# Will this change to a Trainium2 kernel pass its check?

The kernel runs 3 model parts in a row (lintf, moonenc, read2) on the 8 cores of one Trainium2 chip. It is written with Tile and Bass and kept as a source tree under src/, which a build step joins into one file. The check builds it, runs it in the instruction-level simulator with the race detector on, and compares the outputs with a reference. The source before the change passes.

## The change

~~~diff
--- a/src/common/arena.py
+++ b/src/common/arena.py
@@ -3,11 +3,11 @@
 SIZE = {BF: 2, F32: 4}
 REGIONS = {
     "const": (0, 6400),
-    "mail": (6400, 2048),
-    "moon": (8448, 63232),
-    "table": (71680, 55296),
-    "flip": (126976, 55296),
-    "live": (182272, 30560),
+    "mail": (6400, 3136),
+    "moon": (9536, 63232),
+    "table": (72768, 55296),
+    "flip": (128064, 55296),
+    "live": (183360, 29472),
 }
 TOTAL = 212832
 BANKS = 8
--- a/src/common/norms.py
+++ b/src/common/norms.py
@@ -32,14 +32,17 @@
     nc.vector.scalar_tensor_tensor(
         t.shift[:rows, n:n + 1], t.mv[:rows, n, 0:1], -1.0, t.root[:rows, n:n + 1], op0=Alu.mult, op1=Alu.mult
     ).then_inc(k.shift, 1)
-def scale(k, n, h, x, rows, pool=False):
+def scale(k, n, h, x, rows, engine):
     nc, t = k.nc, k.norm
     root, minus = t.root[:rows, n:n + 1], t.shift[:rows, n:n + 1]
-    (nc.gpsimd if pool else nc.scalar).wait_ge(k.shift, n + 1)
-    if pool:
-        nc.gpsimd.tensor_scalar(h, x, root, minus, op0=Alu.mult, op1=Alu.add).then_inc(k.scaled, 1)
+    if engine is nc.vector:
+        engine.drain()
     else:
-        nc.scalar.activation(h, x, Act.Identity, bias=minus, scale=root).then_inc(k.scaled, 1)
+        engine.wait_ge(k.shift, n + 1)
+    if engine is nc.scalar:
+        engine.activation(h, x, Act.Identity, bias=minus, scale=root).then_inc(k.scaled, 1)
+    else:
+        engine.tensor_scalar(h, x, root, minus, op0=Alu.mult, op1=Alu.add).then_inc(k.scaled, 1)
 def finish(k, done, count, *tensors):
     t = k.norm
     done[(k.stat, count)] = [t.st, t.mv, t.root, t.power, *tensors]
--- a/src/common/warm.py
+++ b/src/common/warm.py
@@ -1,9 +1,9 @@
 from src.common.core import whole
-def inline(k, bank, count):
+def inline(k, bank, count, blocks=4):
     ident = k.const.ident
-    wide = ident[:].rearrange("p (o n) -> p o n", o=1).to_broadcast([128, 4, 128])
+    wide = ident[:].rearrange("p (o n) -> p o n", o=1).to_broadcast([128, blocks, 128])
     for _ in range(count):
-        put = k.nc.tensor.matmul(k.banks[bank][:].rearrange("p (o n) -> p o n", o=4), ident[:], wide, start=True, stop=True)
+        put = k.nc.tensor.matmul(k.banks[bank][:, :128 * blocks].rearrange("p (o n) -> p o n", o=blocks), ident[:], wide, start=True, stop=True)
     return put
 def run(k, bank, count):
     done = {}
--- a/src/lintf/finish.py
+++ b/src/lintf/finish.py
@@ -16,8 +16,8 @@
     with k.tc.tile_critical(name="lintf_finish", done=done):
         half(k, t, 0, done)
         k.nc.tensor.nop().then_inc(k.pace, 1)
-        k.nc.vector.drain()
-        k.nc.vector.tensor_copy(x[:], t.y0[0][:, :416]).then_inc(k.e0, 1)
+        k.nc.scalar.wait_ge(k.mm_d, 1)
+        k.nc.scalar.copy(x[:], t.y0[0][:, :416]).then_inc(k.e0, 1)
         done[(k.e0, 1)] = [t.y0[0], x]
         whole(done)
 def second(k, t):
--- a/src/lintf/norm1.py
+++ b/src/lintf/norm1.py
@@ -7,7 +7,7 @@
         norms.shift(k, i - 1, 128)
         if i >= 4:
             k.nc.gpsimd.wait_ge(k.flip, i - 3)
-        norms.scale(k, i - 1, t.h[:, (i - 1) % 3, :], t.x[i - 1][:], 128, pool=True)
+        norms.scale(k, i - 1, t.h[:, (i - 1) % 3, :], t.x[i - 1][:], 128, k.nc.gpsimd)
 def flip(k, t, i):
     k.nc.tensor.wait_ge(k.scaled, i + 1)
     if i >= 4:
--- a/src/lintf/outproj.py
+++ b/src/lintf/outproj.py
@@ -21,7 +21,7 @@
     nc, n = k.nc, k.norm
     norms.gather(k, 0, 2, OWN, EPS)
     norms.shift(k, 0, OWN)
-    norms.scale(k, 0, t.h2[:, :512], t.res[:, :512], OWN)
+    norms.scale(k, 0, t.h2[:, :512], t.res[:, :512], OWN, nc.scalar)
     nc.vector.drain()
     nc.vector.tensor_scalar(t.h2[:, 512:], t.res[:, 512:], n.root[:OWN, 0:1], n.shift[:OWN, 0:1],
                             op0=Alu.mult, op1=Alu.add).then_inc(k.e0, 1)
--- a/src/lintf/plan.py
+++ b/src/lintf/plan.py
@@ -24,10 +24,10 @@
         ("mix", "live", 13856, (128, 6, 128), BF),
         ("mixT", "mail", 0, (128, 8, 6, 16), BF),
         ("mixA", "live", 16928, (128, 8, 96), BF),
-        ("res", "live", 24640, (96, 1024), F32),
+        ("res", "live", 24448, (96, 1024), F32),
         *((f"h2T{c}", "mail", 768 * c, (128, 4, 96), BF) for c in range(2)),
-        ("xr", "live", 18496, (96, 1024), BF),
-        ("h2", "live", 20544, (96, 1024), BF),
+        ("xr", "live", 18304, (96, 1024), BF),
+        ("h2", "live", 20352, (96, 1024), BF),
         *((f"y0_{c}", "flip", 16384 + 1024 * c, (96, 512), BF) for c in range(2)),
     ])
     t.x = [getattr(t, f"x{i}") for i in range(6)]
--- a/src/moonenc/enter.py
+++ b/src/moonenc/enter.py
@@ -50,10 +50,10 @@
     k.nc.gpsimd.memset(t.hd_q[:, :, HEAD:AUG], 0.0).then_inc(k.e0, 1)
     k.nc.gpsimd.wait_ge(k.mm, 3)
     k.nc.gpsimd.memset(t.qM[:], 0.0).then_inc(k.e1, 1)
-def run(k, t, l):
+def run(k, t, l, rows):
     nc, done, c, b = k.nc, {}, k.const, k.banks
     with k.tc.tile_critical(name=f"moon_enter{l}", done=done):
-        norm.run(k, t, "moonenc_g_a", l, 0, 0, 0)
+        norm.run(k, t, rows[:, :WIDTH], "moonenc_g_a", l, 0, 0, 0, 14)
         clear(k, t)
         norm.ready(k, 0, 0)
         for n in range(3):
@@ -68,7 +68,7 @@
         rest(k, t, 1)
         flip(k, t, 1)
         keep_queries(k, t)
-        norms.finish(k, done, 1, t.x)
+        norms.finish(k, done, 1, rows)
         done[(k.flip, 4)] = [t.h, t.hd_k, t.hd_q, c.ident, b[3], b[4], b[5], b[6], b[7]]
         done[(k.flip_a, 1)] = [b[7]]
         done[(k.flip_a, 2)] = [t.kT, b[3]]
--- a/src/moonenc/layer.py
+++ b/src/moonenc/layer.py
@@ -2,9 +2,9 @@
 from src.common.core import BF
 from src.moonenc import enter
 from src.moonenc import attend as second
-def enter_and_share(k, t, l):
+def enter_and_share(k, t, l, rows):
     with exchange.open_(k, 3, t.kA, t.vA) as cc:
-        enter.run(k, t, l)
+        enter.run(k, t, l, rows)
         keys = exchange.gather(cc, 0, t.kA[:], t.kT[:], "R p k t -> S p R k t")
         values = 0
         for i in range(6):
--- a/src/moonenc/mlp.py
+++ b/src/moonenc/mlp.py
@@ -17,7 +17,7 @@
                            Act.Gelu_apprx_tanh).then_inc(k.mm_a, 1)
 def run(k, t, l):
     nc = k.nc
-    norm.run(k, t, "moonenc_g_m", l, 6, 5, 1)
+    norm.run(k, t, t.x[:], "moonenc_g_m", l, 6, 5, 1, 9)
     norm.ready(k, 5, 1)
     nc.scalar.preload_act_table(Act.Gelu_apprx_tanh)
     for g in range(3):
--- a/src/moonenc/norm.py
+++ b/src/moonenc/norm.py
@@ -1,14 +1,13 @@
 from src.common import constants, flips, norms, warm
 from src.moonenc.config import EPS, KP, KT, OWN
-WARM = 9
 BANKS = (7, 5)
-def run(k, t, gain, l, flipped, left_a, left_d):
+def run(k, t, x, gain, l, flipped, left_a, left_d, idle):
     nc = k.nc
     gains = constants.column(k, gain, 4 * l)
-    norms.stats(k, 0, t.x[:], OWN, EPS)
+    norms.stats(k, 0, x, OWN, EPS)
     norms.shift(k, 0, OWN)
-    norms.scale(k, 0, t.h[:], t.x[:], OWN)
-    warm.inline(k, 6, WARM)
+    norms.scale(k, 0, t.h[:], x, OWN, nc.vector)
+    warm.inline(k, 6, idle)
     nc.tensor.wait_ge(k.scaled, 1)
     for g in range(2):
         nc.tensor.wait_ge((k.flip_a, k.flip_d)[g], (left_a, left_d)[g])
--- a/src/moonenc/plan.py
+++ b/src/moonenc/plan.py
@@ -21,15 +21,15 @@
         ("inv", "live", 13344, (96, 8), F32),
         ("qT", "live", 13376, (128, 8, 96), BF),
         ("h", "live", 14912, (96, 416), BF),
-        ("hT", "live", 16064, (128, 4, 96), BF),
+        ("hT", "live", 15872, (128, 4, 96), BF),
         ("qM", "live", 14912, (128, 8, 96), BF),
-        ("x", "live", 16832, (96, 416), F32),
-        ("turn", "live", 18496, (96, 4, 8, 16, 2), F32),
-        ("kB", "live", 18496, (128, 4, 6, 128), BF),
-        ("gT", "live", 18496, (128, 13, 96), BF),
-        ("pT", "live", 24640, (128, 8, 3, 96), BF),
-        ("tab", "live", 29248, (96, 2, 16, 2), F32),
-        ("raw", "live", 29504, (96, 2, 16), BF),
+        ("x", "live", 16640, (96, 416), F32),
+        ("turn", "live", 18304, (96, 4, 8, 16, 2), F32),
+        ("kB", "live", 18304, (128, 4, 6, 128), BF),
+        ("gT", "live", 18304, (128, 13, 96), BF),
+        ("pT", "live", 24448, (128, 8, 3, 96), BF),
+        ("tab", "live", 29056, (96, 2, 16, 2), F32),
+        ("raw", "live", 29312, (96, 2, 16), BF),
         ("mix", "live", 0, (96, 416), BF),
         ("mT", "live", 832, (KP, 4, 96), BF),
         ("y1", "live", 14912, (96, 416), BF),
--- a/src/moonenc/scores.py
+++ b/src/moonenc/scores.py
@@ -1,10 +1,12 @@
-from src.common import flips
+from src.common import flips, warm
 from src.common.core import Alu, AX
 from src.moonenc.config import HEAD, OWN, PAD
 def multiply(k, t, n):
     p, u, half = n // 4, n % 2, n // 2 % 2
     if n >= 3:
         k.nc.tensor.wait_ge(k.score_d, n - 2)
+    if n % 2 == 0:
+        warm.inline(k, n % 3, 1, blocks=3)
     out = k.banks[n % 3][:OWN, :384].rearrange("p (r t) -> p r t", r=4)
     k.nc.tensor.matmul(out, t.qT[:, 2 * p + u, :], t.kA[:, 4 * half:4 * half + 4, p, :], start=True, stop=True).then_inc(k.score, 1)
     if n == 8:
--- a/src/read2/plan.py
+++ b/src/read2/plan.py
@@ -17,20 +17,20 @@
         ("hid", "moon", 21760, (128, 192), BF),
         ("hidT", "moon", 22144, (96, 2, 128), BF),
         ("xT", "mail", 1664, (128, 5, 16), BF),
-        ("xA", "moon", 22816, (128, 8, 5, 16), BF),
+        ("xA", "mail", 1856, (128, 8, 5, 16), BF),
         ("xK", "moon", 24096, (128, 5, 128), BF),
         ("sq", "moon", 25376, (128, 5, 128), BF),
         ("yT", "mail", 0, (128, 8, 5, 16), BF),
-        ("yA", "moon", 27936, (128, 8, 5, 16), BF),
+        ("yA", "mail", 1856, (128, 8, 5, 16), BF),
         ("z", "moon", 29216, (128, 5, 16), F32),
-        ("zT", "mail", 1824, (128, 5, 16), BF),
-        ("hA", "moon", 29696, (128, 8, 5, 16), BF),
+        ("zT", "mail", 1664, (128, 5, 16), BF),
+        ("hA", "mail", 1856, (128, 8, 5, 16), BF),
         ("hf", "moon", 30976, (128, 6, 128), BF),
         ("mx", "moon", 32512, (128, GROUPS), F32),
         ("sums", "moon", 32576, (128, GROUPS), F32),
         ("neg", "moon", 32640, (128, 4), F32),
         ("alpha", "moon", 32672, (128, 4), F32),
-        ("st", "mail", 1984, (128, 2), F32),
+        ("st", "mail", 1824, (128, 2), F32),
         ("sA", "moon", 32736, (128, 8, 2), F32),
         ("wt", "moon", 32800, (128, 8), F32),
         ("all", "moon", 32832, (128, 8), F32),
--- a/src/schedule.py
+++ b/src/schedule.py
@@ -38,13 +38,13 @@
     moonenc_prepare.run(k, mt)
     lintf.finish(k, lt, mt.x)
     n = weights.run("load_table4", n, tables[4:], pace=3)
-    moonenc.enter_and_share(k, mt, 0)
+    moonenc.enter_and_share(k, mt, 0, lt.y0[0])
     lintf.rest(k, lt)
     y0 = lintf.keep_rows(k, lt)
     table.run(k, rt, 3)
     moonenc.attend(k, mt, 0)
     n = weights.run("load_moon1", n, moonenc_plan.mlp_loads(mt, ins, 1) + tables[:2] + moonenc_plan.qkvo_loads(mt, ins, 1), pace=4)
-    moonenc.enter_and_share(k, mt, 1)
+    moonenc.enter_and_share(k, mt, 1, mt.x)
     table.run(k, rt, 4)
     table.run(k, rt, 5)
     moonenc.attend(k, mt, 1)
~~~

## Review

The diff passes lt.y0[0] to moonenc.enter_and_share in src/schedule.py, enlarges the mail region and shifts the moon, table, flip and live regions behind it. This read of src/schedule.py around that hunk asks in which order the lintf, moonenc, table and read2 steps are issued, and which tile plans are made where.

~~~text
$ cat -n src/schedule.py | sed -n '1,70p'
1	from src.common import constants, core, exchange, norms, stream, warm
2	from src.lintf import layer as lintf
3	from src.lintf import plan as lintf_plan
4	from src.moonenc import layer as moonenc
5	from src.moonenc import plan as moonenc_plan
6	from src.moonenc import prepare as moonenc_prepare
7	from src.read2 import layer as read2
8	from src.read2 import plan as read2_plan
9	from src.read2 import table
10	def run(tc, ins, outs):
11	    k = core.Core(tc)
12	    k.const, k.norm = constants.place(k), norms.place(k)
13	    lt, mt, rt = lintf_plan.place(k), moonenc_plan.place(k), read2_plan.place(k)
14	    with tc.manual_schedule():
15	        program(k, lt, mt, rt, ins, outs)
16	    k.close()
17	def program(k, lt, mt, rt, ins, outs):
18	    weights = stream.Stream(k)
19	    tables = read2_plan.table_loads(rt, ins)
20	    weights.vectors("load_vectors", constants.early_loads(k.const, ins))
21	    n = weights.run("load_first", 0, lintf_plan.first_loads(lt, ins), queues=2)
22	    pid = k.nc.sync.partition_id()
23	    norms.prepare(k)
24	    constants.prepare(k)
25	    n = weights.run("load_lintf", n, lintf_plan.later_loads(lt, ins) + moonenc_plan.qkvo_loads(mt, ins, 0))
26	    small = lintf_plan.own_loads(lt, ins, pid) + constants.late_loads(k.const, ins) + moonenc_plan.angle_loads(mt, ins, pid)
27	    n = weights.run("load_small", n, small)
28	    lintf.attend_and_share(k, lt)
29	    warm.run(k, 3, 9)
30	    constants.turn_late(k)
31	    lintf.project_and_share(k, lt)
32	    warm.run(k, 4, 20)
33	    up, dn = moonenc_plan.mlp_loads(mt, ins, 0)[:2], moonenc_plan.mlp_loads(mt, ins, 0)[2:]
34	    n = weights.run("load_moon0", n, up, pace=1)
35	    n = weights.run("load_table2", n, dn + tables[2:4], pace=2)
36	    lintf.expand_and_share(k, lt)
37	    table.run(k, rt, 2)
38	    moonenc_prepare.run(k, mt)
39	    lintf.finish(k, lt, mt.x)
40	    n = weights.run("load_table4", n, tables[4:], pace=3)
41	    moonenc.enter_and_share(k, mt, 0)
42	    lintf.rest(k, lt)
43	    y0 = lintf.keep_rows(k, lt)
44	    table.run(k, rt, 3)
45	    moonenc.attend(k, mt, 0)
46	    n = weights.run("load_moon1", n, moonenc_plan.mlp_loads(mt, ins, 1) + tables[:2] + moonenc_plan.qkvo_loads(mt, ins, 1), pace=4)
47	    moonenc.enter_and_share(k, mt, 1)
48	    table.run(k, rt, 4)
49	    table.run(k, rt, 5)
50	    moonenc.attend(k, mt, 1)
51	    n = weights.run("load_read", n, read2_plan.mlp_loads(rt, ins), pace=5)
52	    read2.fold(k, rt)
53	    read2.enter_and_share(k, rt, mt.x)
54	    moonenc.round_rows(k, mt)
55	    table.run(k, rt, 0)
56	    read2.gate_and_share(k, rt)
57	    table.run(k, rt, 1)
58	    read2.sum_and_share(k, rt)
59	    warm.run(k, 4, 16)
60	    every = read2.read_and_share(k, rt, [y0, mt.y1])
61	    for rows, out in zip(every, outs):
62	        exchange.store_rows(k, rows, out)
63	    warm.run(k, 2, 16)
64	    read2.finish(k, rt, outs[2])
~~~

src/schedule.py line 39 passes mt.x to lintf.finish and line 41 enters the first moonenc layer, with the lintf, moonenc and read2 plans placed at line 13. The diff changes src/lintf/plan.py; this read asks what lies in live, mail and flip for lintf, since res, xr, h2 and y0_0 have fixed offsets there.

~~~text
$ cat -n src/lintf/plan.py | sed -n '1,60p'
1	import concourse.bass as bass
2	from src.common.core import BF, F32
3	def place(k):
4	    t = k.arena.place_all("lintf", [
5	        *((f"x{i}", "table", 2048 * i, (128, 1024), BF) for i in range(6)),
6	        ("hT", "table", 12288, (128, 8, 768), BF),
7	        ("w_qkv", "table", 24576, (128, 3, 8, 128), BF),
8	        ("h", "table", 30720, (128, 3, 1024), BF),
9	        ("elu", "table", 36864, (128, 4, 384), F32),
10	        ("w_g", "table", 43008, (128, 3, 8, 128), BF),
11	        ("row", "table", 49152, (1, 1, 128), F32),
12	        ("rows", "table", 49664, (1, 2, 128), BF),
13	        ("w_o", "flip", 0, (128, 8, 1024), BF),
14	        ("w_up", "flip", 16384, (128, 8, 512), BF),
15	        ("w_dn", "flip", 24576, (128, 4, 1024), BF),
16	        *((f"h2A{c}", "flip", 32768 + 6144 * c, (128, 8, 4, 96), BF) for c in range(2)),
17	        ("hidT", "flip", 45056, (128, 4, 6, 128), BF),
18	        ("qT", "flip", 51200, (128, 768), BF),
19	        ("kT", "flip", 52736, (128, 768), BF),
20	        ("part", "flip", 0, (96, 8, 1024), BF),
21	        ("sT", "live", 0, (128, 2, 2688), BF),
22	        *((f"yp{i}", "live", 2048 * i, (128, 1024), BF) for i in range(6)),
23	        ("va", "live", 12288, (128, 6, 2, 65), BF),
24	        ("mix", "live", 13856, (128, 6, 128), BF),
25	        ("mixT", "mail", 0, (128, 8, 6, 16), BF),
26	        ("mixA", "live", 16928, (128, 8, 96), BF),
27	        ("res", "live", 24640, (96, 1024), F32),
28	        *((f"h2T{c}", "mail", 768 * c, (128, 4, 96), BF) for c in range(2)),
29	        ("xr", "live", 18496, (96, 1024), BF),
30	        ("h2", "live", 20544, (96, 1024), BF),
31	        *((f"y0_{c}", "flip", 16384 + 1024 * c, (96, 512), BF) for c in range(2)),
32	    ])
33	    t.x = [getattr(t, f"x{i}") for i in range(6)]
34	    t.y0 = [t.y0_0, t.y0_1]
35	    t.h2A, t.h2T = [t.h2A0, t.h2A1], [t.h2T0, t.h2T1]
36	    t.yp = [getattr(t, f"yp{i}") for i in range(6)]
37	    return t
38	def first_loads(t, ins):
39	    x = ins["lintf_x"]
40	    loads = [(t.x[i], t.x[i][:], x[128 * i:128 * i + 128, :]) for i in range(6)]
41	    for j, n in enumerate(("w_q", "w_k", "w_v")):
42	        loads.append((t.w_qkv, t.w_qkv[:, j], ins["lintf_" + n].rearrange("(p k) n -> p k n", p=128)))
43	    return loads
44	def later_loads(t, ins):
45	    loads = []
46	    for w, n, order, parts in ((t.w_o, "w_o", "(k p)", 4), (t.w_up, "w_mup", "(p k)", 2), (t.w_dn, "w_mdown", "(k p)", 2)):
47	        src = ins["lintf_" + n].rearrange(f"{order} n -> p k n", p=128)
48	        step = src.shape[1] // parts
49	        loads += [(w, w[:, c * step:(c + 1) * step, :], src[:, c * step:(c + 1) * step, :]) for c in range(parts)]
50	    return loads
51	def own_loads(t, ins, pid):
52	    return [(t.xr, t.xr[16 * i:16 * i + 16, :], ins["lintf_x"][bass.ds(pid * 16 + 128 * i, 16), :]) for i in range(6)]
~~~

src/schedule.py lines 39 to 43 run lintf.finish, the moonenc entry, lintf.rest and keep_rows in that order. The diff moves the copy in src/lintf/finish.py to the scalar engine behind a wait on mm_d; this read asks who increments mm_d, and what follows on y0.

~~~text
$ cat -n src/lintf/finish.py | sed -n '1,60p'
1	from src.common.core import Alu, whole
2	from src.lintf.config import OWN
3	def half(k, t, c, done):
4	    nc, cols = k.nc, slice(512 * c, 512 * c + 512)
5	    out = k.banks[c][:OWN, :]
6	    nc.tensor.matmul(out, k.const.ones[:1, :OWN], k.const.b_mdown[:, cols], start=True, stop=False)
7	    for r in range(8):
8	        put = nc.tensor.matmul(out, k.const.ident[:OWN, :OWN], t.part[:, r, cols], start=False, stop=r == 7)
9	    put.then_inc(k.mm, 1)
10	    nc.vector.wait_ge(k.mm, 1)
11	    nc.vector.tensor_tensor(t.y0[c][:], out, t.res[:, cols], op=Alu.add).then_inc(k.mm_d, 1)
12	    done[(k.mm, 1)] = [t.part, k.const.ones, k.const.b_mdown, k.const.ident, k.banks[c]]
13	    done[(k.mm_d, 1)] = [t.y0[c], t.res, k.banks[c]]
14	def first(k, t, x):
15	    done = {}
16	    with k.tc.tile_critical(name="lintf_finish", done=done):
17	        half(k, t, 0, done)
18	        k.nc.tensor.nop().then_inc(k.pace, 1)
19	        k.nc.vector.drain()
20	        k.nc.vector.tensor_copy(x[:], t.y0[0][:, :416]).then_inc(k.e0, 1)
21	        done[(k.e0, 1)] = [t.y0[0], x]
22	        whole(done)
23	def second(k, t):
24	    done = {}
25	    with k.tc.tile_critical(name="lintf_rest", done=done):
26	        half(k, t, 1, done)
27	        whole(done)
~~~

On src/lintf/finish.py, mm_d is incremented at line 11 by the vector addition; whether other increments reach it is not shown. On src/lintf/plan.py, mixA at line 26 spans 16928 to 18464 (8 times 96 times 2 bytes), while xr moves to 18304, so they share 160 bytes. Does src/common/arena.py, where the diff sets REGIONS, refuse or order such overlaps?

~~~text
$ cat -n src/common/arena.py | sed -n '1,70p'
1	from concourse import mybir
2	BF, F32 = mybir.dt.bfloat16, mybir.dt.float32
3	SIZE = {BF: 2, F32: 4}
4	REGIONS = {
5	    "const": (0, 6400),
6	    "mail": (6400, 2048),
7	    "moon": (8448, 63232),
8	    "table": (71680, 55296),
9	    "flip": (126976, 55296),
10	    "live": (182272, 30560),
11	}
12	TOTAL = 212832
13	BANKS = 8
14	class Arena:
15	    def __init__(self, nc):
16	        self.nc, self.base, self.placed = nc, -(-nc.sbuf_base // 32) * 32, {}
17	        self.slab = nc.sbuf_tensor("slab", [128, TOTAL // 4], F32)
18	        self.slab.__enter__()
19	    def close(self):
20	        self.slab.__exit__(None, None, None)
21	    def place(self, name, region, at, shape, dtype):
22	        first, size = REGIONS[region]
23	        need = SIZE[dtype]
24	        for n in shape[1:]:
25	            need *= n
26	        assert at % 32 == 0 and at + need <= size, f"{name}: {at} + {need} bytes in {region} ({size})"
27	        assert name not in self.placed, name
28	        self.placed[name] = self.nc.alloc_sbuf_tensor_at(name, list(shape), dtype, offset=self.base + first + at)
29	        return self.placed[name]
30	    def place_all(self, prefix, rows):
31	        out = type(prefix, (), {})()
32	        for name, region, at, shape, dtype in rows:
33	            setattr(out, name, self.place(f"{prefix}_{name}", region, at, shape, dtype))
34	        return out
~~~

src/common/arena.py lines 26 to 28 assert alignment, region size and distinct names, and place each tensor at its fixed offset; no assertion there compares tensors. The shared 160 bytes of lintf mixA and xr thus stay open. Lines 27 to 31 of src/schedule.py load small tensors, then attend and project; does src/lintf/layer.py fill mixA before xr is consumed?

~~~text
$ cat -n src/lintf/layer.py | sed -n '1,50p'
1	from src.common import exchange
2	from src.common.core import BF
3	from src.lintf import attend, mlp, outproj
4	from src.lintf import finish as last
5	def attend_and_share(k, t):
6	    with exchange.open_(k, 1, t.mixA) as cc:
7	        attend.run(k, t)
8	        gain = exchange.scatter(cc, 0, t.mixA[:], t.mixT[:].rearrange("p s i a -> p s (i a)"), "R p S t -> S p R t")
9	        exchange.arrived(cc, 0, gain, t.mixA)
10	def project_and_share(k, t):
11	    with exchange.open_(k, 2, *t.h2A) as cc:
12	        outproj.run(k, t)
13	        gains = [exchange.gather(cc, c, t.h2A[c][:], t.h2T[c][:], "R p k t -> S p R k t") for c in range(2)]
14	        for c in range(2):
15	            exchange.arrived(cc, c, gains[c], t.h2A[c])
16	def expand_and_share(k, t):
17	    with exchange.open_(k, 2, t.part) as cc:
18	        mlp.run(k, t)
19	        gain = 0
20	        for i in range(6):
21	            gain += exchange.scatter(cc, 0, t.part[16 * i:16 * i + 16], t.yp[i][:], "R (S a) n -> S a R n", sent=1)
22	        exchange.arrived(cc, 0, gain, t.part)
23	        exchange.left(k, cc, 1, 6, *t.yp)
24	def finish(k, t, x):
25	    last.first(k, t, x)
26	def rest(k, t):
27	    last.second(k, t)
28	def keep_rows(k, t):
29	    rows = k.nc.dram_tensor("y0_mine", [96, 1024], BF)
30	    for c in range(2):
31	        k.nc.sync.dma_start(out=rows[:, 512 * c:512 * c + 512], in_=t.y0[c][:])
32	    return rows
~~~

src/lintf/layer.py lines 6 to 9 scatter mixT into mixA, before outproj.run at line 12. Whether the mixA write is ordered against the xr load was not shown. This read of src/lintf/outproj.py, which the diff edits, asks where xr and mixA are read, on which engine, and into what.

~~~text
$ cat -n src/lintf/outproj.py | sed -n '1,60p'
1	from src.common import constants, flips, norms, warm
2	from src.common.core import Alu, whole
3	from src.lintf.config import EPS, KT, OWN
4	FLIP_BANKS = (2, 3)
5	def multiply(k, t):
6	    for c in range(2):
7	        cols = slice(512 * c, 512 * c + 512)
8	        for r in range(8):
9	            k.nc.tensor.matmul(k.banks[c][:OWN, :], t.mixA[:, r, :], t.w_o[:, r, cols], start=r == 0, stop=False)
10	        k.nc.tensor.matmul(k.banks[c][:OWN, :], k.const.ones[:1, :OWN], k.const.b_o[:, cols], start=False, stop=True).then_inc(k.mm, 1)
11	        if c == 0:
12	            k.nc.tensor.nop().then_inc(k.pace, 1)
13	def residual(k, t):
14	    for c in range(2):
15	        cols = slice(512 * c, 512 * c + 512)
16	        k.nc.vector.wait_ge(k.mm, c + 1)
17	        k.nc.vector.tensor_tensor(t.res[:, cols], k.banks[c][:OWN, :], t.xr[:, cols], op=Alu.add).then_inc(k.mm_d, 1)
18	        k.nc.vector.drain()
19	        norms.piece(k, 0, c, t.res[:, cols], OWN)
20	def normalize(k, t):
21	    nc, n = k.nc, k.norm
22	    norms.gather(k, 0, 2, OWN, EPS)
23	    norms.shift(k, 0, OWN)
24	    norms.scale(k, 0, t.h2[:, :512], t.res[:, :512], OWN)
25	    nc.vector.drain()
26	    nc.vector.tensor_scalar(t.h2[:, 512:], t.res[:, 512:], n.root[:OWN, 0:1], n.shift[:OWN, 0:1],
27	                            op0=Alu.mult, op1=Alu.add).then_inc(k.e0, 1)
28	def flip(k, t):
29	    nc = k.nc
30	    nc.tensor.wait_ge(k.scaled, 1)
31	    nc.tensor.wait_ge(k.e0, 1)
32	    for g in range(2):
33	        flips.flip(k, FLIP_BANKS[g], [t.h2[:, n::KT] for n in range(4 * g, 4 * g + 4)], OWN).then_inc(k.flip, 1)
34	def keep(k, t):
35	    nc = k.nc
36	    gain, bias = constants.column(k, "lintf_g_m"), constants.column(k, "lintf_b_m")
37	    nc.scalar.wait_ge(k.flip, 1)
38	    nc.vector.wait_ge(k.flip, 2)
39	    for g, engine in enumerate((nc.scalar, nc.vector)):
40	        for n in range(4 * g, 4 * g + 4):
41	            put = flips.gain_out(engine, t.h2T[g][:, n - 4 * g, :], k.half(FLIP_BANKS[g])[:, (n - 4 * g) * OWN:(n - 4 * g + 1) * OWN],
42	                                 gain[:, n:n + 1], bias[:, n:n + 1])
43	        put.then_inc((k.flip_a, k.flip_d)[g], 1)
44	def run(k, t):
45	    done, c, b = {}, k.const, k.banks
46	    with k.tc.tile_critical(name="lintf_project", done=done):
47	        multiply(k, t)
48	        residual(k, t)
49	        normalize(k, t)
50	        warm.inline(k, 4, 10)
51	        flip(k, t)
52	        keep(k, t)
53	        norms.finish(k, done, 1, t.res)
54	        done[(k.mm, 2)] = [t.mixA, t.w_o, c.ones, c.b_o, b[0], b[1]]
55	        done[(k.mm_d, 2)] = [t.xr, t.res, b[0], b[1]]
56	        done[(k.e0, 1)] = [t.res, t.h2, k.norm.root, k.norm.shift]
57	        done[(k.flip, 2)] = [t.h2, c.ident, b[2], b[3], b[4]]
58	        done[(k.flip_a, 1)] = [t.h2T[0], c.late_f, b[2]]
59	        done[(k.flip_d, 1)] = [t.h2T[1], c.late_f, b[3]]
60	        whole(done)
~~~

src/lintf/outproj.py line 17 reads xr on the vector engine after the eight matmuls of line 9 for the same half of the columns have together read all of mixA, so both contents are needed at once. Who wins, and whether the two writes are ordered, is unshown. src/lintf/layer.py opens an exchange with mixA; what do open_, scatter and arrived in src/common/exchange.py order or declare for that tile?

~~~text
$ cat -n src/common/exchange.py | sed -n '1,75p'
1	CORES = [list(range(8))]
2	def open_(k, sems, *buffers):
3	    return k.tc.collective(replica_groups=CORES, shared_outs=[b[:] for b in buffers], sems=sems)
4	def gather(cc, n, into, source, pattern, sent=None):
5	    return cc.remote_dma_broadcast_einops(into, source, remote_sem=cc.sems[n], repeat=pattern, local_sem=cc.sems[sent] if sent else None)
6	def scatter(cc, n, into, source, pattern, sent=None):
7	    return cc.remote_dma_broadcast_einops(into, source, remote_sem=cc.sems[n], rearrange=pattern, local_sem=cc.sems[sent] if sent else None)
8	def arrived(cc, n, gain, *buffers):
9	    cc.wait_inc(cc.sems[n], gain, acquire=[b[:] for b in buffers])
10	def left(k, cc, n, sends, *sources):
11	    cc.wait_inc(cc.sems[n], sends * k.nc.gpsimd.remote_dma_broadcast_local_sem_inc, acquire_for_writing=[s[:] for s in sources],
12	                block_collective=True)
13	def store_rows(k, every, out):
14	    rows = out.rearrange("(i r a) n -> r i a n", i=6, r=8)
15	    for r in range(8):
16	        k.nc.sync.dma_start(out=rows[r], in_=every[r].rearrange("(i a) n -> i a n", i=6))
~~~

src/common/exchange.py lines 3 and 9 hand mixA to collective as shared_outs and to wait_inc as acquire; how these order it against the xr load lies in the libraries. This grep over lib/concourse asks where collective and the tracking of overwritten memory are defined.

~~~text
$ grep -rnE 'def collective|shared_outs|stale|overwritten|def manual_schedule|another tensor|uninitiali|different tensor|owner' lib/concourse
(library or docs, not printed)
~~~

The grep pointed to manual_schedule and collective_wait_slots at lib/concourse/tile_rust.pyi lines 667 and 695, and to check_uninitialized_reads at timeline_sim.py line 176; it did not show how overlaps are treated. This grep over docs asks how overlapping tensors placed by alloc_sbuf_tensor_at are ordered, and whether reading a clobbered tensor is reported.

~~~text
$ grep -rnE 'alloc_sbuf_tensor_at|overlap.*(tensor|tile)|(tensor|tile).*overlap|another (tensor|tile)|other tensor|shared_outs' docs
(library or docs, not printed)
~~~

The grep pointed to docs/trainium-docs/programming-models/02-tile.md, line 154, where tensors that alloc_sbuf_tensor_at placed on shared bytes under different names are called aliases, and to line 323. It did not say what a read of a clobbered alias does. Do the lines from 150 say whether such a read is refused, reported or left to the values?

~~~text
$ cat -n docs/trainium-docs/programming-models/02-tile.md | sed -n '150,166p'
(library or docs, not printed)
~~~

Line 154 of 02-tile.md, in a list on critical sections with done=, has Tile order accesses to such aliases beyond a section and where it meets other code, the way it orders overlapping accesses to a single tensor; those lines did not say that a read of overwritten bytes is refused. This grep over the simulator file bass_interp.py asks whether the simulator, besides unwritten bytes, tracks which tensor last wrote the bytes read.

~~~text
$ grep -rnE '(last|since) (written|wrote)|(written|wrote|overwrote|clobber)[a-z]* .*(through|tensor|tile|alias)|[Uu]ninitialized.*(read|NaN|tensor)|def .*(uninit|poison|shadow|memory_read|tile_write)|belongs to' lib/concourse/bass_interp.py
(library or docs, not printed)
~~~

Those bass_interp.py lines did not show whether the last writer of a byte is tracked. Line 64 of 02-tile.md, printed by the earlier grep, speaks of a simulator report at the read in a case that may get past the compile: a value carried from one loop iteration to the next on bytes shared with another tile written in that loop. This last grep in docs asks whether such a report also covers tensors placed by alloc_sbuf_tensor_at.

~~~text
$ grep -rnE '(simulator|race detector|CoreSim|MultiCoreSim).*(uninit|unwritten|stale|overwritten|another|wrong value|alias)|(uninit|unwritten|overwritten|alias).*(simulator|race detector|CoreSim)' docs/trainium-docs/programming-models
(nothing)
~~~

The last grep printed nothing, so whether the simulator reports clobbered hand-placed tensors was not shown. Decided by offsets: lintf mixA ends at 16928 + 1536 = 18464 and xr begins at 18304, so 160 bytes per partition are shared. Open: mm_d counts, warm banks, mail sharing in read2, the later life of y0_0. How does the check classify the overlap?

## Verdict

1. The diff moves lintf xr from live 18496 to 18304 and leaves mixA at 16928. mixA has 8 x 96 x 2 = 1536 bytes per partition (src/lintf/plan.py line 26) and ends at 18464. Before, 32 bytes separated them; now 160 bytes, 80 columns of xr, are shared on partitions 0 to 95.
2. src/schedule.py line 27 loads xr; line 28 scatters into mixA (src/lintf/layer.py lines 6 to 9); line 31 runs outproj. There src/lintf/outproj.py line 9 reads mixA and line 17 reads xr afterwards. Both contents must be alive together.
3. src/common/arena.py lines 26 to 28 do not compare tensors, so placement accepts it. 02-tile.md line 154 says that Tile orders accesses to aliases at the edges of critical sections with done=, and mixA is declared in shared_outs, so a data race or a cycle of waits is less likely. Ordering does not restore the lost xr columns.
4. The vector addition at line 17 therefore likely reads bytes that are now mixA's. The simulator's treatment of this for hand-placed tensors was not shown; wrong values is the alternative.
5. Left open: other increments of mm_d before the scalar copy, the PSUM bank of the added warm matmuls, mail sharing of xA, yA and hA in read2 (1856 + 1280 = 3136 fits the region), and who overwrites y0_0 in flip. The overlap weighs most.

Forecast: bad read.

## The check

~~~text
tile_stack_lintf_moonenc_read2.py: 43 modules, 1718 lines
E   concourse.bass_interp.WorkerFailure: Worker process crashed during simulation: 1 (exit code 1), 2 (exit code 1), 3 (exit code 1), 4 (exit code 1), 5 (exit code 1), 6 (exit code 1), 7 (exit code 1), 8 (exit code 1)
E   Worker 1 raised RuntimeError: Attempt to read data for sbuf tensor timed_kernel/lintf_xr_148 (id: 61) accessed memory that's potentially conflicting with
E     - timed_kernel/lintf_mixA_144 (debug: Some(OpDebugInfo(OpDebugInfoData { op_name: None, tensorizer_id: None, filename: Some("tile_stack_lintf_moonenc_read2.py"), lineno: Some(31), bass_funcname: Some("common_arena__Arena.place"), kernel_name: Some("test_tile_stack_lintf_moonenc_read2:timed_kernel"), 
E    [len(self.mem_ids) = 152]
E   caused by RuntimeError: in instruction I-958: OpDebugInfo(OpDebugInfoData { op_name: None, tensorizer_id: None, filename: Some("tile_stack_lintf_moonenc_read2.py"), lineno: Some(633), bass_funcname: Some("lintf_outproj__residual"), kernel_name: Some("test_tile_stack_lintf_moonenc_read2:timed_kernel"), 
E   (The other workers' errors are in this exception's `raised`, and on stderr.)
1 failed
~~~

## Finding the cause

The check answered with the message that lintf_xr at residual reads memory conflicting with lintf_mixA, which matches the 160 shared bytes from 18304 to 18464. For a patch that moves mixA down by 192, this grep asks which placements in src/ use the live region, and at what offsets.

~~~text
$ grep -rnE '"live"' src
src/common/arena.py:10:    "live": (183360, 29472),
src/moonenc/plan.py:16:        ("kA", "live", 0, (128, 8, 4, 96), BF),
src/moonenc/plan.py:17:        ("vA", "live", 6144, (128, 6, 8, 53), BF),
src/moonenc/plan.py:18:        ("hd_k", "live", 11232, (96, 8, 64), BF),
src/moonenc/plan.py:19:        ("hd_q", "live", 12256, (96, 8, 64), BF),
src/moonenc/plan.py:20:        ("mx", "live", 13280, (96, 8, 2), F32),
src/moonenc/plan.py:21:        ("inv", "live", 13344, (96, 8), F32),
src/moonenc/plan.py:22:        ("qT", "live", 13376, (128, 8, 96), BF),
src/moonenc/plan.py:23:        ("h", "live", 14912, (96, 416), BF),
src/moonenc/plan.py:24:        ("hT", "live", 15872, (128, 4, 96), BF),
src/moonenc/plan.py:25:        ("qM", "live", 14912, (128, 8, 96), BF),
src/moonenc/plan.py:26:        ("x", "live", 16640, (96, 416), F32),
src/moonenc/plan.py:27:        ("turn", "live", 18304, (96, 4, 8, 16, 2), F32),
src/moonenc/plan.py:28:        ("kB", "live", 18304, (128, 4, 6, 128), BF),
src/moonenc/plan.py:29:        ("gT", "live", 18304, (128, 13, 96), BF),
src/moonenc/plan.py:30:        ("pT", "live", 24448, (128, 8, 3, 96), BF),
src/moonenc/plan.py:31:        ("tab", "live", 29056, (96, 2, 16, 2), F32),
src/moonenc/plan.py:32:        ("raw", "live", 29312, (96, 2, 16), BF),
src/moonenc/plan.py:33:        ("mix", "live", 0, (96, 416), BF),
src/moonenc/plan.py:34:        ("mT", "live", 832, (KP, 4, 96), BF),
src/moonenc/plan.py:35:        ("y1", "live", 14912, (96, 416), BF),
src/lintf/plan.py:21:        ("sT", "live", 0, (128, 2, 2688), BF),
src/lintf/plan.py:22:        *((f"yp{i}", "live", 2048 * i, (128, 1024), BF) for i in range(6)),
src/lintf/plan.py:23:        ("va", "live", 12288, (128, 6, 2, 65), BF),
src/lintf/plan.py:24:        ("mix", "live", 13856, (128, 6, 128), BF),
src/lintf/plan.py:26:        ("mixA", "live", 16928, (128, 8, 96), BF),
src/lintf/plan.py:27:        ("res", "live", 24448, (96, 1024), F32),
src/lintf/plan.py:29:        ("xr", "live", 18304, (96, 1024), BF),
src/lintf/plan.py:30:        ("h2", "live", 20352, (96, 1024), BF),
~~~

The overlap is settled, but read2 puts xA, yA, hA and others into mail, and that was left open earlier. This grep asks which placements in src/ lie in mail, so that a second fault from the same change can be seen in time.

~~~text
$ grep -rnE '"mail"' src
src/common/arena.py:6:    "mail": (6400, 3136),
src/moonenc/plan.py:14:        ("kT", "mail", 0, (128, 4, 96), BF),
src/moonenc/plan.py:15:        ("v", "mail", 768, (96, 8, 53), BF),
src/read2/plan.py:11:        ("o", "mail", 0, (128, 576), BF),
src/read2/plan.py:19:        ("xT", "mail", 1664, (128, 5, 16), BF),
src/read2/plan.py:20:        ("xA", "mail", 1856, (128, 8, 5, 16), BF),
src/read2/plan.py:23:        ("yT", "mail", 0, (128, 8, 5, 16), BF),
src/read2/plan.py:24:        ("yA", "mail", 1856, (128, 8, 5, 16), BF),
src/read2/plan.py:26:        ("zT", "mail", 1664, (128, 5, 16), BF),
src/read2/plan.py:27:        ("hA", "mail", 1856, (128, 8, 5, 16), BF),
src/read2/plan.py:33:        ("st", "mail", 1824, (128, 2), F32),
src/read2/plan.py:41:        ("res", "mail", 0, (128, 576), BF),
src/lintf/plan.py:25:        ("mixT", "mail", 0, (128, 8, 6, 16), BF),
src/lintf/plan.py:28:        *((f"h2T{c}", "mail", 768 * c, (128, 4, 96), BF) for c in range(2)),
~~~

The two lists showed that in live, mixA moved to 16736 would end at 18272, below xr at 18304 and above lintf mix, and that xA, yA and hA in mail share offset 1856. This grep asks where read2 writes and reads those three, to see whether one is still needed after the next is filled.

~~~text
$ grep -rnE '\.(xA|yA|hA)\b' src/read2
src/read2/layer.py:7:    with exchange.open_(k, 1, t.xA) as cc:
src/read2/layer.py:9:        gain = exchange.gather(cc, 0, t.xA[:], t.xT[:], "R p k a -> S p R k a")
src/read2/layer.py:10:        exchange.arrived(cc, 0, gain, t.xA)
src/read2/layer.py:12:    with exchange.open_(k, 1, t.yA) as cc:
src/read2/layer.py:14:        gain = exchange.scatter(cc, 0, t.yA[:], t.yT[:], "R p S k a -> S p R k a")
src/read2/layer.py:15:        exchange.arrived(cc, 0, gain, t.yA)
src/read2/layer.py:17:    with exchange.open_(k, 1, t.hA) as cc:
src/read2/layer.py:19:        gain = exchange.gather(cc, 0, t.hA[:], t.zT[:], "R p k a -> S p R k a")
src/read2/layer.py:20:        exchange.arrived(cc, 0, gain, t.hA)
src/read2/readout.py:9:    nc.vector.tensor_copy(t.xK[:].rearrange("p k (r a) -> p k r a", r=8), t.hA[:].rearrange("p r k a -> p k r a")).then_inc(k.e3, 1)
src/read2/readout.py:133:    done[(k.e3, 6)] = [t.hA, t.xK, t.hf, k.const.cols]
src/read2/gate.py:16:    nc.vector.tensor_copy(t.xK[:].rearrange("p k (r a) -> p k r a", r=8), t.xA[:].rearrange("p r k a -> p k r a")).then_inc(k.e0, 1)
src/read2/gate.py:57:        done[(k.e0, 1)] = [t.xA]
src/read2/gather.py:5:        nc.vector.tensor_reduce(t.z[:], t.yA[:].rearrange("p r k a -> p k a r"), axis=AX.X, op=Alu.add)
src/read2/gather.py:8:        done[(k.e0, 1)] = [t.yA, t.xT, t.z, t.zT]
~~~

The grep showed xA read in gate.py, yA in gather.py and hA in readout.py, one exchange after the other. The diff also puts zT on the bytes of xT at 1664. This read of src/read2/gather.py asks whether zT is written while xT is still needed.

~~~text
$ cat -n src/read2/gather.py | sed -n '1,30p'
1	from src.common.core import Alu, AX, whole
2	def run(k, t):
3	    nc, done = k.nc, {}
4	    with k.tc.tile_critical(name="read_gather", done=done):
5	        nc.vector.tensor_reduce(t.z[:], t.yA[:].rearrange("p r k a -> p k a r"), axis=AX.X, op=Alu.add)
6	        nc.vector.drain()
7	        nc.vector.tensor_tensor(t.zT[:], t.z[:], t.xT[:], op=Alu.add).then_inc(k.e0, 1)
8	        done[(k.e0, 1)] = [t.yA, t.xT, t.z, t.zT]
9	        whole(done)
~~~

Line 7 of src/read2/gather.py reads xT and writes zT in one vector instruction with equal shapes, and no later read of xT stood in those lines. The list for live shows 16736 free between lintf mix and xr. Does moving mixA there let the check run through?

The message names lintf_xr, read in residual of src/lintf/outproj.py at line 17, as conflicting with lintf_mixA. src/lintf/plan.py line 29 now places xr at live 18304, while line 26 keeps mixA at 16928 with 8 x 96 x 2 = 1536 bytes, up to 18464. The shared 160 bytes hold the first 80 columns of xr. src/schedule.py line 27 loads xr, then line 28 scatters mixT into mixA through src/lintf/layer.py line 8, which overwrites those columns before line 17 of src/lintf/outproj.py adds them. The change moved res, xr and h2 down by 192 bytes and left mixA behind, although 32 bytes were all that lay between mixA and xr.

~~~diff
--- a/src/lintf/plan.py
+++ b/src/lintf/plan.py
@@ -23,7 +23,7 @@
         ("va", "live", 12288, (128, 6, 2, 65), BF),
         ("mix", "live", 13856, (128, 6, 128), BF),
         ("mixT", "mail", 0, (128, 8, 6, 16), BF),
-        ("mixA", "live", 16928, (128, 8, 96), BF),
+        ("mixA", "live", 16736, (128, 8, 96), BF),
         ("res", "live", 24448, (96, 1024), F32),
         *((f"h2T{c}", "mail", 768 * c, (128, 4, 96), BF) for c in range(2)),
         ("xr", "live", 18304, (96, 1024), BF),
~~~

With mixA from 16736 to 18272 the read of xr should find the bytes that the load wrote, and the message should be gone. The check likely passes; the moved mm_d wait, the added warm matmuls and the new norm input have not been traced to the end.

~~~text
tile_stack_lintf_moonenc_read2.py: 43 modules, 1718 lines
E   concourse.bass_interp.WorkerRaceCondition: Worker process crashed during simulation: 1 (exit code 1), 2 (exit code 1), 3 (exit code 1), 4 (exit code 1), 5 (exit code 1), 6 (exit code 1), 7 (exit code 1), 8 (exit code 1)
E   Worker 1 raised bass_rust.RaceCondition: Multi-core race on timed_kernel/read_yA_222: prior op issued by core 0, current op issued by core 4 (detected on core 0)
E   WRITE(timed_kernel/read_yA_222) without proper synchronization with prior op READ(timed_kernel/read_xA_218) which is core 0 DVE instruction #215, but this WRITE is only synchronized with core 0 DVE instructions through #209.
E   Prior Instruction I-2877 : DVE TensorCopy wait:S[DMAHOSTGEN0_88]>=64 out=[dt.bfloat16@timed_kernel/read_xK_219_set:[[640, 128], [1, 640]]] in=[dt.bfloat16@timed_kernel/read_xA_218_set:[[640, 128], [16, 5], [80, 8], [1, 16]]]  update:S[e0]++1 layer=timed_kernel
E   Current Instruction I-2934 :  PL RemoteDMABroadcastHostgenTriggerAnt wait:S[monotonic_255]>=R[Pool_monotonic_255_cnt] out=[dt.bfloat16@timed_kernel/read_yA_222_set:[[640, 128], [1, 640]]] in=[dt.bfloat16@timed_kernel/read_yT_221_set:[[640, 128], [1, 640]]] contiguous_bytes=160 remote_sem=146 remote_sem_name=collective_4_88 local_sem_update=SyncUpdate(sync_type='semaphore', id=155, ant_name='DMAHOSTGEN1_88', update_mode='sem-add-imm', update_value=16, update_reg=None) src_stride_d=160 src_stride_i=262144 src_stride_j=0 dst_stride_s=160 dst_stride_i=262144 dst_stride_j=0 dim_i=128 dim_j=1 dst_shared=False cce=0 cce_dtype=0 replica_group_size=8 port_peer_only=False  layer=timed_kernel
E   Prior READ AP: PhysicalAccessPattern(ap=[[640, 128], [16, 5], [80, 8], [1, 16]], offset=0, dtype=dt.bfloat16, dynamic_ap_info=None, memref='timed_kernel/read_xA_218', memsetref='timed_kernel/read_xA_218_set', shape_register=None, bass_ap=None)
E   Current WRITE AP: PhysicalAccessPattern(ap=[[640, 128], [1, 80]], offset=320, dtype=dt.bfloat16, dynamic_ap_info=None, memref='timed_kernel/read_yA_222', memsetref='timed_kernel/read_yA_222_set', shape_register=None, bass_ap=None)
E   Shadow view of prior READ:1667
E   Shadow view of current WRITE:1659
E   Prior Instruction Traceback:
E     File "test_sim_stack_lintf_moonenc_read2.py", line 1161, in test_tile_stack_lintf_moonenc_read2
E       _rtest()
E     File "test_sim_stack_lintf_moonenc_read2.py", line 867, in test_tile_stack_lintf_moonenc_read2
E       _ret = tile_stack_lintf_moonenc_read2_kernel(tc, ins, outs)
E     File "src/main.py:13, in tile_stack_lintf_moonenc_read2_kernel
E       schedule__run(tc, ins, outs)
E     File "src/schedule.py:15, in schedule__run
E       schedule__program(k, lt, mt, rt, ins, outs)
E     File "src/schedule.py:56, in schedule__program
E       read2_layer__gate_and_share(k, rt)
E     File "src/read2/layer.py:13, in read2_layer__gate_and_share
E       read2_gate__run(k, t)
E     File "src/read2/gate.py:53, in read2_gate__run
E       read2_gate__hidden(k, t)
E     File "src/read2/gate.py:16, in read2_gate__hidden
E       nc.vector.tensor_copy(t.xK[:].rearrange("p k (r a) -> p k r a", r=8), t.xA[:].rearrange("p r k a -> p k r a")).then_inc(k.e0, 1)
E   Current Instruction Traceback:
E     File "test_sim_stack_lintf_moonenc_read2.py", line 1161, in test_tile_stack_lintf_moonenc_read2
E       _rtest()
E     File "test_sim_stack_lintf_moonenc_read2.py", line 867, in test_tile_stack_lintf_moonenc_read2
E       _ret = tile_stack_lintf_moonenc_read2_kernel(tc, ins, outs)
E     File "src/main.py:13, in tile_stack_lintf_moonenc_read2_kernel
E       schedule__run(tc, ins, outs)
E     File "src/schedule.py:15, in schedule__run
E       schedule__program(k, lt, mt, rt, ins, outs)
E     File "src/schedule.py:56, in schedule__program
E       read2_layer__gate_and_share(k, rt)
E     File "src/read2/layer.py:14, in read2_layer__gate_and_share
E       gain = common_exchange__scatter(cc, 0, t.yA[:], t.yT[:], "R p S k a -> S p R k a")
E     File "src/common/exchange.py:7, in common_exchange__scatter
...
E       trigger = self.tc.nc.gpsimd.remote_dma_broadcast_einops(
E     File "concourse/bass.py", line 830, in remote_dma_broadcast_einops
E   (The other workers' errors are in this exception's `raised`, and on stderr.)
1 failed
~~~

The moved mixA removed the first message; a race now stands between core 4 writing yA and core 0 reading xA at gate.py line 16. The grep showed layer.py opening yA at line 12. This read of src/read2/layer.py asks whether gate, gather and readout run inside the blocks that release yA and hA.

~~~text
$ cat -n src/read2/layer.py | sed -n '1,40p'
1	from src.common import exchange
2	from src.common.core import BF
3	from src.read2 import enter, gate, gather, merge, readout
4	def fold(k, t):
5	    gate.fold(k, t)
6	def enter_and_share(k, t, x):
7	    with exchange.open_(k, 1, t.xA) as cc:
8	        enter.run(k, t, x)
9	        gain = exchange.gather(cc, 0, t.xA[:], t.xT[:], "R p k a -> S p R k a")
10	        exchange.arrived(cc, 0, gain, t.xA)
11	def gate_and_share(k, t):
12	    with exchange.open_(k, 1, t.yA) as cc:
13	        gate.run(k, t)
14	        gain = exchange.scatter(cc, 0, t.yA[:], t.yT[:], "R p S k a -> S p R k a")
15	        exchange.arrived(cc, 0, gain, t.yA)
16	def sum_and_share(k, t):
17	    with exchange.open_(k, 1, t.hA) as cc:
18	        gather.run(k, t)
19	        gain = exchange.gather(cc, 0, t.hA[:], t.zT[:], "R p k a -> S p R k a")
20	        exchange.arrived(cc, 0, gain, t.hA)
21	def read_and_share(k, t, rows):
22	    every = [k.nc.dram_tensor(f"rows{n}", [8, *one.shape], BF) for n, one in enumerate(rows)]
23	    with exchange.open_(k, 2 + len(rows), t.sA, t.oA, *every) as cc:
24	        readout.run(k, t)
25	        for n, one in enumerate(rows):
26	            gain = exchange.gather(cc, 2 + n, every[n][:], one[:], "R p n -> S R p n")
27	            exchange.arrived(cc, 2 + n, gain, every[n])
28	        stats = exchange.gather(cc, 0, t.sA[:], t.st[:], "R p n -> S p R n")
29	        parts = exchange.gather(cc, 1, t.oA[:], t.o[:], "R p n -> S p R n")
30	        exchange.arrived(cc, 0, stats, t.sA)
31	        exchange.arrived(cc, 1, parts, t.oA)
32	    return every
33	def finish(k, t, out):
34	    merge.run(k, t)
35	    k.nc.scalar.dma_start(out=out[:, :], in_=t.res[:])
~~~

Lines 12 and 17 of src/read2/layer.py open yA and hA before gate.run and gather.run, which read xA and yA, so sharing bytes with the buffer still to be read is likely at risk in this order. This read of src/read2/plan.py asks whether moon 27936, where yA stood, is still free.

~~~text
$ cat -n src/read2/plan.py | sed -n '4,50p'
4	    t = k.arena.place_all("read", [
5	        *((f"tab{q}", "table", 9216 * q, (128, 8, 576), BF) for q in range(PAIRS)),
6	        *((f"wide{q}", "flip", 9216 * q, (128, 4, 1024), BF) for q in range(PAIRS)),
7	        *((f"last{q}", "flip", 9216 * q + 8192, (128, 512), BF) for q in range(PAIRS)),
8	        ("P", "moon", 0, (128, 3, 512), BF),
9	        ("PT", "moon", 3072, (128, 3, 4, 128), BF),
10	        ("acc", "moon", 6144, (128, 576), F32),
11	        ("o", "mail", 0, (128, 576), BF),
12	        ("diag", "moon", 9600, (128, 8, 128), BF),
13	        ("w_gu", "moon", 13312, (128, 5, 2, 192), BF),
14	        ("w_dn", "moon", 17152, (96, 2, 640), BF),
15	        ("x2", "moon", 19712, (16, 640), BF),
16	        ("sg", "moon", 20992, (128, 192), F32),
17	        ("hid", "moon", 21760, (128, 192), BF),
18	        ("hidT", "moon", 22144, (96, 2, 128), BF),
19	        ("xT", "mail", 1664, (128, 5, 16), BF),
20	        ("xA", "mail", 1856, (128, 8, 5, 16), BF),
21	        ("xK", "moon", 24096, (128, 5, 128), BF),
22	        ("sq", "moon", 25376, (128, 5, 128), BF),
23	        ("yT", "mail", 0, (128, 8, 5, 16), BF),
24	        ("yA", "mail", 1856, (128, 8, 5, 16), BF),
25	        ("z", "moon", 29216, (128, 5, 16), F32),
26	        ("zT", "mail", 1664, (128, 5, 16), BF),
27	        ("hA", "mail", 1856, (128, 8, 5, 16), BF),
28	        ("hf", "moon", 30976, (128, 6, 128), BF),
29	        ("mx", "moon", 32512, (128, GROUPS), F32),
30	        ("sums", "moon", 32576, (128, GROUPS), F32),
31	        ("neg", "moon", 32640, (128, 4), F32),
32	        ("alpha", "moon", 32672, (128, 4), F32),
33	        ("st", "mail", 1824, (128, 2), F32),
34	        ("sA", "moon", 32736, (128, 8, 2), F32),
35	        ("wt", "moon", 32800, (128, 8), F32),
36	        ("all", "moon", 32832, (128, 8), F32),
37	        ("tiny", "moon", 32864, (128, 4), F32),
38	        ("ms", "moon", 32896, (128, 1), F32),
39	        ("rstd", "moon", 32928, (128, 1), F32),
40	        ("oA", "moon", 38272, (128, 8, 576), BF),
41	        ("res", "mail", 0, (128, 576), BF),
42	    ])
43	    for name in ("tab", "wide", "last"):
44	        setattr(t, name, [getattr(t, f"{name}{q}") for q in range(PAIRS)])
45	    return t
46	def mlp_loads(t, ins):
47	    out = []
48	    for j, n in enumerate(("w_gate", "w_up")):
49	        src = ins["read2_" + n]
50	        out.append((t.w_gu, t.w_gu[:, :4, j, :], src[:512].rearrange("(k p) n -> p k n", p=128)))
~~~

In src/read2/plan.py sq ends at 25376 + 1280 = 26656 and z begins at 29216, so 27936 to 29216 is free in read2's moon list. yA can lie there while xA and hA share mail 1856, since gate.run ends before hA is opened. Does the check pass with that?

The race names a write of read_yA from core 4 into core 0 and a read of read_xA by instruction 215 of core 0's vector engine, at src/read2/gate.py line 16; the write was ordered after vector instructions through 209. The change places xA, yA and hA at mail 1856 (src/read2/plan.py lines 20, 24 and 27). src/read2/layer.py line 12 opens the exchange with yA as the shared buffer, and line 13 then runs gate, which reads xA. The permission for other cores to write yA thus likely goes out before xA has been read. hA is opened at line 17, while line 18 reads yA, so the pair yA and hA stands in the same order.

~~~diff
--- a/src/read2/plan.py
+++ b/src/read2/plan.py
@@ -21,7 +21,7 @@
         ("xK", "moon", 24096, (128, 5, 128), BF),
         ("sq", "moon", 25376, (128, 5, 128), BF),
         ("yT", "mail", 0, (128, 8, 5, 16), BF),
-        ("yA", "mail", 1856, (128, 8, 5, 16), BF),
+        ("yA", "moon", 27936, (128, 8, 5, 16), BF),
         ("z", "moon", 29216, (128, 5, 16), F32),
         ("zT", "mail", 1664, (128, 5, 16), BF),
         ("hA", "mail", 1856, (128, 8, 5, 16), BF),
~~~

Core 4 writes yA at moon 27936, away from xA, so this race should be gone, and hA no longer meets yA. hA shares bytes with xA, whose read ends before line 17. The check likely passes; the scalar copy and the warm matmuls are still untraced.

~~~text
tile_stack_lintf_moonenc_read2.py: 43 modules, 1718 lines
Relative error of output 0 in the simulator: 3.072e-03
Relative error of output 1 in the simulator: 3.531e-03
Relative error of output 2 in the simulator: 9.626e-03
1 passed
~~~

The fix was run again with one part left out at a time (lines of the changed kernel):
- src/lintf/plan.py:26: needed; without it: E   concourse.bass_interp.WorkerFailure: Worker process crashed during simulation: 1 (exit code 1), 2 (exit code 1), 3 (exit code 1), 4 (exit code 1), 5 (exit code 1), 6 (exit code 1), 7 (exit code 1)
- src/read2/plan.py:24: needed; without it: E   concourse.bass_interp.WorkerRaceCondition: Worker process crashed during simulation: 1 (exit code 1), 2 (exit code 1), 3 (exit code 1), 4 (exit code 1), 5 (exit code 1), 6 (exit code 1), 7 (exit c

## Why

In src/lintf/plan.py xr moved to live 18304 while mixA ended at 18464. src/schedule.py loads xr at line 27 and fills mixA at line 28; src/lintf/outproj.py line 17 then read xr, and the first run named that conflict. With mixA moved, core 4's write of yA raced with core 0's read of xA, both at mail 1856. The last run passed, with both edits needed; yA with hA was not isolated.

The first patch took the three buffers as used one exchange after the other, but src/read2/layer.py opens yA's exchange at line 12, before gate.run at line 13 reads xA.

In these runs an exchange buffer failed on bytes of a tile filled before its exchange opened and read after; separate bytes held, as did hA on bytes of xA, read before hA's exchange opened.

Read before the verdict: src/schedule.py:1-70, src/lintf/plan.py:1-60, src/lintf/finish.py:1-60, src/common/arena.py:1-70, src/lintf/layer.py:1-50, src/lintf/outproj.py:1-60, src/common/exchange.py:1-75, docs/trainium-docs/programming-models/02-tile.md:150-166.
